# Will this change to a Trainium2 kernel pass its check?

The kernel runs 3 model parts in a row (gemma1b, dsv2, olmo1) on the 8 cores of one Trainium2 chip. It is written with Tile and Bass and kept as a source tree under src/, which a build step joins into one file. The check builds it, runs it in the instruction-level simulator with the race detector on, and compares the outputs with a reference. The source before the change passes.

## The change

~~~diff
--- a/src/gemma1b/finish.py
+++ b/src/gemma1b/finish.py
@@ -1,7 +1,7 @@
 from src.common.consts import Batch
 from src.common.kit import ALU, F32, I32
 from src.common.norms import squares, token_scale
-from src.common.ops import act_copy, tt, turn
+from src.common.ops import act_copy, copy, tt, turn
 from src.gemma1b.config import EACH, KT
 from src.gemma1b.mlp import total
 from src.gemma1b.out import norm_end, norm_room, norm_start, own
@@ -26,21 +26,33 @@
     a = token_scale(k, norm_room(k, g)[0], ready, scale, 2048, bank, ones)
     k.m["yr", g] = k.exchange.gather(sb[f"yr{g}"].bitcast(I32)[:].rearrange("p r a b -> p r (a b)"), src.bitcast(I32)[:].rearrange("p a b -> p (a b)"),
                                       "R p f -> S p R f", after=[a, k.m["y0b", g]])
-def turn_rows(k, g, banks):
-    sb, done, before = k.sb, [], k.m.get("y0 read")
-    k.pe.wait(k.m["y0b", g])
+def _turn(k, n, src, out, banks):
+    done = []
     for b, k0, k1 in ((banks[0], 0, 5), (banks[1], 5, 9)):
         k.pe.wait(k.banks.free[b])
         for kt in range(k0, k1):
-            t = turn(k, k.banks.turn(b, EACH, 128, 128 * (kt - k0)), y0_of(k, g)[:, kt, :], k.c["ident"], mark=kt == k1 - 1)
-        k.act.wait(t, before)
-        e = k.banks.free[b] = act_copy(k, sb["y0_tok"][:, 128 * k0 : 128 * k1], k.banks.turn(b, EACH, 128 * (k1 - k0)))
+            t = turn(k, k.banks.turn(b, n, 128, 128 * (kt - k0)), src[:, kt, :], k.c["ident"], mark=kt == k1 - 1)
+        k.act.wait(t)
+        e = k.banks.free[b] = act_copy(k, out[:, 128 * k0 : 128 * k1], k.banks.turn(b, n, 128 * (k1 - k0)))
         done.append(e)
+    return done
+def spread_rows(k, g):
+    k.pool.wait(k.m["yr", g], k.m["up done", 2], k.pool.last)
+    out = k.sb[f"y0_side{g}"][:].rearrange("p k (r t) -> p r k t", r=8)
+    k.m["y0 side", g] = copy(k.pool, out, k.sb[f"yr{g}"][:, :, 0:9, :])
+def turn_all_rows(k, g, banks):
+    k.pe.wait(k.m["y0 side", g])
+    k.act.wait(k.m["up done", 2])
+    done = _turn(k, 128, k.sb[f"y0_side{g}"], k.sb[f"y0_rows{g}"], banks)
+    k.m["rows", f"y0_{g}"] = k.stream.load(k.rows[f"y0_{g}"][:, :], k.sb[f"y0_rows{g}"][:], done)
+def turn_rows(k, g, banks):
+    sb = k.sb
+    k.pe.wait(k.m["y0b", g])
+    done = _turn(k, EACH, y0_of(k, g), sb["y0_tok"], banks)
     k.act.wait(done)
     batch = Batch(k, k.act, f"y0_own{g}")
-    batch.load(k.y0_own[EACH * g : EACH * g + EACH, :], sb["y0_tok"][:])
+    batch.load(k.y0_own[:, :], sb["y0_tok"][:])
     k.m["y0 read"] = batch.mark()
-    k.m.setdefault("y0 own", []).append(k.m["y0 read"])
 def send_rows(k):
-    k.m["rows", "y0"] = k.exchange.gather(k.rows["y0"][:, :, :], k.y0_own[:, :], after=k.m["y0 own"])
+    k.m["rows", "y0_2"] = k.exchange.gather(k.rows["y0_2"][:, :, :], k.y0_own[:, :], after=[k.m["y0 read"]])
 
--- a/src/gemma1b/plan.py
+++ b/src/gemma1b/plan.py
@@ -7,6 +7,7 @@
         ("w_q", [128, 9, 256], BF), ("w_o", [128, 2, 1152], BF),
         *((f"w_{way}{a}", [128, 8, 9, 16 - 8 * a], BF) for way in ("src", "dst") for a in (0, 1)))
     row("B", 0, ("w_gate", [128, KT * FF + PAD], BF), ("w_up", [128, KT * FF + PAD], BF), ("w_down", [128, 7, 1152], BF))
+    row("B", 0, *((f"y0_side{g}", [128, KT, 128], BF) for g in (0, 1)), *((f"y0_rows{g}", [128, 1152], BF) for g in (0, 1)))
     row("C", 22656, ("junk", [128, 3, 1152], BF), ("x48", [48, 1152], BF))
     at = row("D", 0, ("mask", [128, 2, 384], BF), ("cos", [128, 3, 128], BF), ("sin", [128, 3, 128], BF), ("head_gains", [1, 512], BF),
              ("ck", [128, 3, 256], F32), ("sk", [128, 3, 256], F32), ("cq", [128, 2, 256], F32), ("sq", [128, 2, 256], F32),
--- a/src/main.py
+++ b/src/main.py
@@ -19,18 +19,19 @@
     gemma_plan.place(k)
     dsv2_plan.place(k)
     olmo1_plan.place(k)
-    shapes = {"y0": [8, 48, 1152], "y1_0": [128, 8, 256], "y1_1a": [128, 8, 128], "y1_1b": [128, 8, 128], "y2": [48, 8, 256]}
-    rows = k.rows = {name: nc.dram_tensor(f"rows_{name}", shape, BF, addr_space="Shared") for name, shape in shapes.items()}
-    k.y0_own = nc.dram_tensor("y0_own", [48, 1152], BF)
+    shapes = {"y0_0": [128, 1152], "y0_1": [128, 1152], "y0_2": [8, 16, 1152], "y1_0": [128, 8, 256], "y1_1a": [128, 8, 128],
+              "y1_1b": [128, 8, 128], "y2": [48, 8, 256]}
+    space = lambda name: {} if name in ("y0_0", "y0_1") else {"addr_space": "Shared"}
+    rows = k.rows = {name: nc.dram_tensor(f"rows_{name}", shape, BF, **space(name)) for name, shape in shapes.items()}
+    k.y0_own = nc.dram_tensor("y0_own", [16, 1152], BF)
     done = {}
     with tc.tile_critical(name="all", done=done):
         schedule.run(k)
         done.update(k.finished.done())
     store = lambda out, in_: nc.sync.dma_start(out=out, in_=in_, cond=k.sp_pid == 0, max_dma_last_dim=2304)
-    for g in range(3):
-        for c in (0, 576):
-            out = outs[0][128 * g : 128 * g + 128, c : c + 576].rearrange("(r i) d -> r i d", r=8)
-            store(out, rows["y0"][:, 16 * g : 16 * g + 16, c : c + 576])
+    for g in (0, 1):
+        store(outs[0][128 * g : 128 * g + 128, :], rows[f"y0_{g}"][:, :])
+    store(outs[0][256:384, :], rows["y0_2"].rearrange("r i d -> (r i) d"))
     store(outs[1][0:128, :], rows["y1_0"].rearrange("p r c -> p (r c)"))
     store(outs[2][:, :], rows["y2"].rearrange("p r c -> p (r c)"))
     halves = outs[1][128:256, :].rearrange("p (r i c) -> p i r c", r=8, i=2)
--- a/src/phases/dsv2.py
+++ b/src/phases/dsv2.py
@@ -44,6 +44,7 @@
     attend.turn_probs(k, 0, 1, 3)
     attend.mix(k, 0, 0, 6)
     attend.mix(k, 0, 1, 7)
+    finish.spread_rows(k, 0)
 def second_half(k):
     gemma1b_down(k, 2)
     lift_half(k, 1, (4, 5, 0, 1))
@@ -53,8 +54,9 @@
     attend.scores(k, 1, 1, 5)
     out.send(k, 0, 2)
     mlp.zero_rows(k)
+    finish.spread_rows(k, 1)
     attend.softmax(k, 1, (4, 5))
-    finish.turn_rows(k, 0, (0, 1))
+    finish.turn_all_rows(k, 0, (0, 1))
     finish.start(k, 2, 6)
     finish.end(k, 2, 7)
     attend.turn_probs(k, 1, 0, 2)
@@ -67,5 +69,5 @@
     stream_for_mlp(k, 1)
     second_half(k)
     stream_for_mlp(k, 2)
-    finish.turn_rows(k, 1, (2, 3))
+    finish.turn_all_rows(k, 1, (2, 3))
 
--- a/src/phases/last.py
+++ b/src/phases/last.py
@@ -24,7 +24,7 @@
     project.prepare(k)
     down(0, 0, 1, 2, 3, banks=(5, 6, 7, 5))
     out.send(k, 1, 4)
-    k.m["kT free"] = k.m["up done", 2]
+    k.m["kT free"] = [k.m["up done", 2], k.m["rows", "y0_0"], k.m["rows", "y0_1"]]
     inputs.load_keys(k, 0, k.m["query", 1, 1])
     for i in range(3):
         inputs.load_projection(k, i, k.m["down 1", 2])
@@ -63,7 +63,7 @@
     turn_keys(k, (6, 7), 8, 9, 10, 11)
     inputs.load_values(k, 0, k.m["keys read", 2])
     rows.rows(k, 0, 5)
-    for name in ("y0", "y1_0"):
+    for name in ("y0_0", "y0_1", "y0_2", "y1_0"):
         k.finished.output(k.sp, name)
     attend.scores(k, 0, 96, 4)
     up(2, 3)
~~~

## Review

Row B at offset 0 starts with w_gate, w_up and w_down, and the new tiles y0_side and y0_rows are placed in row B from the same offset 0. This look asks which other placements in src/ use row B or any row, and where row itself is defined.

~~~text
$ grep -rnE 'row\("[A-Z]"|def row|def at\b|"[ABCD]", |KT =|KT,|FF =|PAD =|OWN =|EACH =|GROUPS =' src
src/olmo1/plan.py:4:    row("B", 0, ("o_kT", [128, 96, 128], BF), ("o_w", [128, 3, 16, 256], BF))
src/olmo1/plan.py:5:    row("C", 0, ("o_keys", [128, 2, 32, 128], BF))
src/olmo1/plan.py:6:    at = row("C", 0, ("o_v0", [128, 64, 128], BF), ("y1T", [128, 8, 2, 48], BF), ("o_c", [128, 16, 48], BF), ("o_sq", [128, 16, 48], BF),
src/olmo1/plan.py:9:    row("D", 36864, ("o_v1", [128, 16, 128], BF))
src/olmo1/plan.py:10:    at = row("D", 46272, ("o_v2", [128, 16, 128], BF), ("o_wo", [128, 16, 256], BF))
src/olmo1/plan.py:12:    at = row("D", 40960, ("o_e", [96, 128], F32), ("o_p", [96, 128], BF), ("o_pT", [128, 96], BF), ("o_qk", [128, 4, 48], BF),
src/olmo1/plan.py:15:    row("D", 25600, ("o_cg", [128, 16, 48], BF))
src/olmo1/plan.py:16:    row("D", 31232, ("o_s", [128, 96], F32))
src/olmo1/out.py:12:def rows(k, bank):
src/gemma1b/config.py:1:TOKENS, D, HEAD, FF = 384, 1152, 256, 864
src/gemma1b/config.py:2:KT = 9
src/gemma1b/config.py:3:OWN = 48
src/gemma1b/config.py:8:PAD = 128 * 7 - FF
src/gemma1b/config.py:10:GROUPS, EACH = 3, 16
src/gemma1b/inputs.py:5:from src.gemma1b.config import FF, GROUPS, HIDDEN, KT, PAD, PARTS, WINDOW
src/gemma1b/turn_x.py:4:from src.gemma1b.config import EPS, KT, OWN
src/gemma1b/plan.py:2:from src.gemma1b.config import EACH, FF, GROUPS, KT, OWN, PAD
src/gemma1b/plan.py:6:    row("A", 0, ("x_tok", [128, 3, 1152], BF), ("xT", [128, 9, 384], BF), ("w_k", [128, 9, 256], BF), ("w_v", [128, 9, 256], BF),
src/gemma1b/plan.py:9:    row("B", 0, ("w_gate", [128, KT * FF + PAD], BF), ("w_up", [128, KT * FF + PAD], BF), ("w_down", [128, 7, 1152], BF))
src/gemma1b/plan.py:10:    row("C", 22656, ("junk", [128, 3, 1152], BF), ("x48", [48, 1152], BF))
src/gemma1b/plan.py:11:    at = row("D", 0, ("mask", [128, 2, 384], BF), ("cos", [128, 3, 128], BF), ("sin", [128, 3, 128], BF), ("head_gains", [1, 512], BF),
src/gemma1b/plan.py:16:    at = row("D", at, ("mixT", [128, 2, 192], BF), ("cos_q", [128, 2, 128], BF), ("sin_q", [128, 2, 128], BF))
src/gemma1b/plan.py:18:    at = row("D", 32768, ("xo", [128, KT, OWN], BF), ("x1", [128, KT, OWN], F32), ("nsq", [128, KT, OWN], BF), ("yg", [128, KT, OWN], F32))
src/gemma1b/plan.py:20:        at = row("D", at, (f"h_src{g}", [128, KT, EACH], BF), (f"yr_src{g}", [128, KT + 2, EACH], BF))
src/gemma1b/plan.py:21:    at = row("D", at, ("y0_tok", [16, 1152], BF))
src/gemma1b/plan.py:24:        row("D", BLOCK * g + 4096, (f"y_src{g}", [128, 8, KT, EACH], BF), (f"y_dst{g}", [128, 8, KT, EACH], BF))
src/gemma1b/plan.py:25:    row("D", BLOCK * 2, ("hT2", [128, 8, KT, EACH], BF), ("hid2", [128, 7, 128], BF), ("gate2", [128, 7, 128], BF))
src/gemma1b/plan.py:26:    at = row("D", 43712, *((f"hT{g}", [128, 8, KT, EACH], BF) for g in (0, 1)), *((f"hid{g}", [128, 7, 128], BF) for g in (0, 1)),
src/gemma1b/out.py:5:from src.gemma1b.config import D, EACH, KT, OWN
src/gemma1b/out.py:52:    y = k.banks.acc(y_bank, 128, 2 * KT * 8 * count).rearrange("p (r k g t) -> p g k t r", r=2, k=KT, g=count)
src/gemma1b/out.py:54:    gain = k.g["g_a2"].unsqueeze(2).unsqueeze(3).to_broadcast([128, KT, EACH // 2, 2])
src/common/arena.py:27:    def row(self, zone, at, *items):
src/common/ops.py:27:def rowmax(k, out, a):
src/common/softmax.py:3:def row_softmax(k, name, parts, scale):
src/dsv2/config.py:1:TOKENS, D, FF = 256, 2048, 684
src/dsv2/config.py:6:PAD = 128 * 6 - FF
src/dsv2/config.py:7:GROUPS = ((0, 48), (48, 80), (128, 128))
src/dsv2/rows.py:2:def rows(k, tile, bank, tiles=(0, 1)):
src/dsv2/plan.py:5:    row("C", 0, ("d_wq", [128, 9, 384], BF), ("d_wkv", [128, 9, 192], BF), ("d_lift", [128, 4, 512], BF), ("d_wo", [128, 16, 256], BF),
src/dsv2/plan.py:7:    at = row("C", 24704, ("d_wq_raw", [128, 16, 384], BF), ("d_wkv_raw", [128, 16, 192], BF))
(55 lines in all)
~~~

The other user of row B is o_kT and o_w in src/olmo1/plan.py line 4, also at offset 0. Which lines of src/ place or touch yr, w_gate, w_up, o_kT and "up done"?

~~~text
$ grep -rnE 'yr\{|"yr|w_gate|w_up\b|o_kT|up done|kT free|y0 side|y0_tok|y0 own|y0_own|"y0|rows\["y0|y0b|y0 read' src
src/olmo1/project.py:38:    dve.wait(k.m["o_qkv"], k.m["o_scale"], k.m["y0 read"])
src/olmo1/plan.py:4:    row("B", 0, ("o_kT", [128, 96, 128], BF), ("o_w", [128, 3, 16, 256], BF))
src/olmo1/attend.py:5:    k.pe.wait(k.m["o_q"], k.m["o_kT"], k.banks.free[bank] if first == 0 else None)
src/olmo1/attend.py:7:        k.m["o_S"] = mm(k, k.banks.acc(bank, 128, 1, pair), k.sb["o_kT"][:, slot(pair), :], k.sb["o_q"][:, pair : pair + 1], True, True, mark=pair == last - 1)
src/olmo1/keys.py:10:    out, src = sb["o_kT"][:, pair : pair + 8, :].rearrange("p a s -> p (a s)"), k.banks.turn(bank, 128, 1024)
src/olmo1/keys.py:12:    lane.wait(t, k.m["kT free"])
src/olmo1/keys.py:14:    k.m.setdefault("o_kT", []).append(e)
src/main.py:10:        "gemma1b_w_q": (None, HEADS), "gemma1b_w_o": (HEADS, None), "gemma1b_w_gate": (None, ALL), "gemma1b_w_up": (None, ALL), "gemma1b_w_down": (ALL, None),
src/main.py:12:        "dsv2_w_gate": (None, ALL), "dsv2_w_up": (None, ALL), "dsv2_w_down": (ALL, None),
src/main.py:22:    shapes = {"y0": [8, 48, 1152], "y1_0": [128, 8, 256], "y1_1a": [128, 8, 128], "y1_1b": [128, 8, 128], "y2": [48, 8, 256]}
src/main.py:24:    k.y0_own = nc.dram_tensor("y0_own", [48, 1152], BF)
src/main.py:33:            store(out, rows["y0"][:, 16 * g : 16 * g + 16, c : c + 576])
src/gemma1b/inputs.py:49:    for name in ("w_gate", "w_up"):
src/gemma1b/mlp.py:6:    for w, bank in zip(("w_gate", "w_up"), banks):
src/gemma1b/mlp.py:11:        if w == "w_gate":
src/gemma1b/mlp.py:19:    for w, bank, out in (("w_gate", banks[0], sb["gate2"]), ("w_up", banks[1], sb[f"hid{g}"])):
src/gemma1b/mlp.py:26:    k.m["up done", g] = t
src/gemma1b/plan.py:9:    row("B", 0, ("w_gate", [128, KT * FF + PAD], BF), ("w_up", [128, KT * FF + PAD], BF), ("w_down", [128, 7, 1152], BF))
src/gemma1b/plan.py:20:        at = row("D", at, (f"h_src{g}", [128, KT, EACH], BF), (f"yr_src{g}", [128, KT + 2, EACH], BF))
src/gemma1b/plan.py:21:    at = row("D", at, ("y0_tok", [16, 1152], BF))
src/gemma1b/finish.py:12:    return k.sb[f"yr_src{g}"][:, 0:9, :]
src/gemma1b/finish.py:18:    k.m["y0b", g] = tt(k.dve, y, yg, sb["x1"][:, :, own(g)], ALU.add)
src/gemma1b/finish.py:20:        k.m["y0 sq", g] = squares(k, y, k.m["y0b", g], sq)
src/gemma1b/finish.py:22:    sb, src = k.sb, k.sb[f"yr_src{g}"]
src/gemma1b/finish.py:24:    ready = [k.m["y0 sq", g], k.m["twos"]]
src/gemma1b/finish.py:27:    k.m["yr", g] = k.exchange.gather(sb[f"yr{g}"].bitcast(I32)[:].rearrange("p r a b -> p r (a b)"), src.bitcast(I32)[:].rearrange("p a b -> p (a b)"),
src/gemma1b/finish.py:28:                                      "R p f -> S p R f", after=[a, k.m["y0b", g]])
src/gemma1b/finish.py:30:    sb, done, before = k.sb, [], k.m.get("y0 read")
src/gemma1b/finish.py:31:    k.pe.wait(k.m["y0b", g])
src/gemma1b/finish.py:37:        e = k.banks.free[b] = act_copy(k, sb["y0_tok"][:, 128 * k0 : 128 * k1], k.banks.turn(b, EACH, 128 * (k1 - k0)))
src/gemma1b/finish.py:40:    batch = Batch(k, k.act, f"y0_own{g}")
src/gemma1b/finish.py:41:    batch.load(k.y0_own[EACH * g : EACH * g + EACH, :], sb["y0_tok"][:])
src/gemma1b/finish.py:42:    k.m["y0 read"] = batch.mark()
src/gemma1b/finish.py:43:    k.m.setdefault("y0 own", []).append(k.m["y0 read"])
src/gemma1b/finish.py:45:    k.m["rows", "y0"] = k.exchange.gather(k.rows["y0"][:, :, :], k.y0_own[:, :], after=k.m["y0 own"])
src/phases/last.py:27:    k.m["kT free"] = k.m["up done", 2]
src/phases/last.py:43:    inputs.load_values(k, 2, k.m["y0 read"])
src/phases/last.py:66:    for name in ("y0", "y1_0"):
src/phases/mlp.py:7:    inputs.load_up(k, "w_up", 1, 0, 9, k.m["hT", 0])
src/phases/attention.py:30:        inputs.load_up(k, "w_gate", 0, k0, k0 + 3)
(55 lines in all)
~~~

Zone B's other placements matter for the four new tiles. This look opens src/dsv2/plan.py: does DSV2 place any tile in zone B, and where do the yr tiles that spread_rows reads lie?

~~~text
$ cat -n src/dsv2/plan.py | sed -n '1,50p'
1	from src.common.kit import BF, F32
2	from src.dsv2.config import FF, GROUPS, PAD
3	def place(k):
4	    row = k.sb.row
5	    row("C", 0, ("d_wq", [128, 9, 384], BF), ("d_wkv", [128, 9, 192], BF), ("d_lift", [128, 4, 512], BF), ("d_wo", [128, 16, 256], BF),
6	        ("d_down", [128, 6, 2048], BF))
7	    at = row("C", 24704, ("d_wq_raw", [128, 16, 384], BF), ("d_wkv_raw", [128, 16, 192], BF))
8	    assert at <= k.sb.at["d_down"] + 5 * 4096
9	    row("A", 0, ("d_gate", [128, 16 * FF + PAD], BF), ("d_up", [128, 16 * FF + PAD], BF))
10	    at = row("D", 43712, *((f"yr{h}", [128, 8, 11, 16], BF) for h in (0, 1)),
11	             *((f"kvT{h}", [128, 512], BF) for h in (0, 1)), *((f"kv_src{h}", [128, 64], BF) for h in (0, 1)),
12	             *((f"k_raw{h}", [128, 128], BF) for h in (0, 1)))
13	    at = row("D", at, ("qn", [128, 2, 256], BF), ("q_raw", [128, 256], BF), ("q_rot", [128, 256], BF), ("d_t1", [128, 128], F32),
14	        ("d_t2", [128, 128], F32), ("d_cosT", [128, 256], BF), ("d_sinT", [128, 256], BF), ("d_mix_src", [128, 2, 128], BF),
15	        ("k_rot", [128, 256], BF), ("kn", [128, 2, 256], BF), ("fold", [128, 384], F32))
16	    assert k.sb.at["fold"] == 58304 and at <= 60096
17	    row("D", 56768, ("fold2", [128, 384], F32))
18	    row("D", 60096, ("x2", [128, 2, 256], F32))
19	    row("D", 0, ("lat_sq0", [128, 4, 128], BF), ("lat_r0", [128, 128], F32), ("d_prob0", [128, 2, 128], F32), ("d_probn0", [128, 2, 128], BF),
20	        ("d_probT0", [128, 2, 128], BF), ("d_v", [128, 2, 256], BF), ("d_mix0", [128, 8, 2, 128], BF))
21	    row("D", 8704, ("lat_sq1", [128, 4, 128], BF), ("lat_r1", [128, 128], F32), ("d_probn1", [128, 2, 256], BF), ("d_probT1", [128, 2, 256], BF))
22	    row("D", 13312, ("d_mix1", [128, 8, 2, 128], BF))
23	    row("D", 17408, ("xg1", [128, 8, 258], BF), ("d_prob1", [128, 2, 256], F32))
24	    row("D", 27136, ("xg0", [128, 8, 258], BF), ("xg_src", [128, 2, 258], BF))
25	    row("D", 12288, ("x2_sq", [128, 2, 256], BF))
26	    row("D", 0, ("r2", [128, 256], F32), ("d_a", [128, 6, 128], BF))
27	    row("D", 3584, ("y1_tok", [128, 2, 256], BF), *((f"d_hid{g}", [128, 6, n], BF) for g, (_, n) in enumerate(GROUPS)), ("y1b", [128, 2, 256], BF))
28	    row("D", 8704, *((f"d_y_src{g}", [128, 8, 2, n], BF) for g, (_, n) in enumerate(GROUPS)))
29	    for g, place_ in enumerate((58560, 43712, 32768)):
30	        row("D", place_, (f"d_y_dst{g}", [128, 8, 2, GROUPS[g][1]], BF))
~~~

The order of instructions on the engines decides the waits of the new code. This look opens src/phases/dsv2.py: where does turn_rows stand in the DSV2 phase?

~~~text
$ cat -n src/phases/dsv2.py | sed -n '1,75p'
1	from src.dsv2 import attend, inputs, lift, mlp, out, project
2	from src.gemma1b import finish
3	from src.gemma1b import mlp as g_mlp
4	from src.phases.mlp import gemma1b_down, late_end
5	def queries(k, g, banks):
6	    for part, bank in zip((2, 0, 1), banks):
7	        project.query_tile(k, g, part, bank)
8	    project.rotate_queries(k, g, banks[0])
9	def lift_half(k, g, banks):
10	    a, b, c, d = banks
11	    lift.latent_squares(k, g)
12	    lift.keys(k, g, 0, a)
13	    lift.keys(k, g, 1, b)
14	    lift.latent_scales(k, g, c)
15	    lift.values(k, g, d)
16	    lift.scale_keys(k, g, 0, a)
17	    lift.scale_keys(k, g, 1, b)
18	def stream_for_mlp(k, part):
19	    if part == 0:
20	        inputs.load_up(k, "gate", 0, [k.m["y", 0].ready, k.m["x1", 2], k.m["y_attn", 1]])
21	        inputs.load_up(k, "gate", 4, k.m["y", 1].ready)
22	        inputs.load_up(k, "gate", 8, k.m["yr", 1].ready)
23	    elif part == 1:
24	        inputs.load_tiles(k, "w_o", 0, 16, k.m["kvT", 0].ready)
25	        for name, k0 in (("gate", 12), ("up", 0), ("up", 4), ("up", 8)):
26	            inputs.load_up(k, name, k0)
27	        inputs.load_up(k, "up", 12, k.m["d_mix", 0])
28	    else:
29	        inputs.load_down(k, range(6), k.m["xg", 0])
30	def first_half(k):
31	    project.latents(k, 0, 4)
32	    late_end(k)
33	    project.rotate_keys(k, 0, 5)
34	    queries(k, 0, (5, 6, 7))
35	    g_mlp.late_product(k, 2)
36	    lift_half(k, 0, (4, 5, 2, 3))
37	    project.latents(k, 1, 0)
38	    attend.scores(k, 0, 0, 6)
39	    attend.scores(k, 0, 1, 7)
40	    attend.softmax(k, 0, (6, 7))
41	    project.rotate_keys(k, 1, 1)
42	    queries(k, 1, (5, 0, 1))
43	    attend.turn_probs(k, 0, 0, 2)
44	    attend.turn_probs(k, 0, 1, 3)
45	    attend.mix(k, 0, 0, 6)
46	    attend.mix(k, 0, 1, 7)
47	def second_half(k):
48	    gemma1b_down(k, 2)
49	    lift_half(k, 1, (4, 5, 0, 1))
50	    out.w_o(k, 0, 3)
51	    out.residual(k, 0, 3)
52	    attend.scores(k, 1, 0, 4)
53	    attend.scores(k, 1, 1, 5)
54	    out.send(k, 0, 2)
55	    mlp.zero_rows(k)
56	    attend.softmax(k, 1, (4, 5))
57	    finish.turn_rows(k, 0, (0, 1))
58	    finish.start(k, 2, 6)
59	    finish.end(k, 2, 7)
60	    attend.turn_probs(k, 1, 0, 2)
61	    attend.turn_probs(k, 1, 1, 3)
62	    attend.mix(k, 1, 0, 0)
63	    attend.mix(k, 1, 1, 1)
64	def dsv2_attention(k):
65	    stream_for_mlp(k, 0)
66	    first_half(k)
67	    stream_for_mlp(k, 1)
68	    second_half(k)
69	    stream_for_mlp(k, 2)
70	    finish.turn_rows(k, 1, (2, 3))
~~~

The last phase sets kT free and reports the outputs. This look opens src/phases/last.py: where does it call send_rows, use "up done" and load and turn the olmo1 keys?

~~~text
$ cat -n src/phases/last.py | sed -n '1,80p'
1	from src.common import act_tables
2	from src.common.warm import warm
3	from src.dsv2 import mlp, out, rows
4	from src.gemma1b import finish
5	from src.olmo1 import attend, inputs, project
6	from src.olmo1 import out as o_out
7	from src.phases.keys import turn_keys
8	from src.phases.mlp import UP
9	def dsv2_mlp_and_olmo1(k):
10	    up = lambda g, j: mlp.up_tile(k, g, j, UP[j % 2])
11	    def down(g, *quads, banks=(0, 1, 2, 3)):
12	        for n in quads:
13	            mlp.down(k, g, n // 2, n % 2, banks[n], n % 2 == 1)
14	    act_tables.use(k, "silu")
15	    out.start_scales(k, 0)
16	    warm(k, 5, 5)
17	    out.end_scales(k, 0, 5)
18	    for j in range(6):
19	        up(0, j)
20	    mlp.silu(k, 0)
21	    out.w_o(k, 1, 4)
22	    mlp.product(k, 0)
23	    out.residual(k, 1, 4)
24	    project.prepare(k)
25	    down(0, 0, 1, 2, 3, banks=(5, 6, 7, 5))
26	    out.send(k, 1, 4)
27	    k.m["kT free"] = k.m["up done", 2]
28	    inputs.load_keys(k, 0, k.m["query", 1, 1])
29	    for i in range(3):
30	        inputs.load_projection(k, i, k.m["down 1", 2])
31	    inputs.load_keys(k, 1, [k.m["kn", 1, 1], k.m["d_v", 1], k.m["d_out", 1]])
32	    up(1, 0), up(1, 1)
33	    turn_keys(k, (4, 5), 0, 1)
34	    up(1, 2), up(1, 3)
35	    turn_keys(k, (4, 5), 2, 3)
36	    inputs.load_keys(k, 2, k.m["keys read", 0])
37	    up(1, 4), up(1, 5)
38	    mlp.silu(k, 1)
39	    finish.turn_rows(k, 2, (4, 5))
40	    mlp.finish(k, 0, 6)
41	    project.send(k)
42	    inputs.load_wo(k, k.m["y1b", 0, 1])
43	    inputs.load_values(k, 2, k.m["y0 read"])
44	    inputs.load_values(k, 3, ())
45	    mlp.product(k, 1)
46	    out.start_scales(k, 1)
47	    down(1, 0, 1, 2, 3)
48	    finish.send_rows(k)
49	    out.end_scales(k, 1, 5)
50	    act_tables.use(k, "exp")
51	    up(2, 0)
52	    project.center(k, 4)
53	    up(2, 1)
54	    turn_keys(k, (6, 7), 4, 5)
55	    for i in range(3):
56	        project.project(k, i, 5)
57	    project.token_scales(k, 4)
58	    turn_keys(k, (6, 7), 6, 7)
59	    inputs.load_values(k, 1, k.m["keys read", 1])
60	    up(2, 2)
61	    project.rotate(k, 4, 5)
62	    mlp.finish(k, 1, 4)
63	    turn_keys(k, (6, 7), 8, 9, 10, 11)
64	    inputs.load_values(k, 0, k.m["keys read", 2])
65	    rows.rows(k, 0, 5)
66	    for name in ("y0", "y1_0"):
67	        k.finished.output(k.sp, name)
68	    attend.scores(k, 0, 96, 4)
69	    up(2, 3)
70	    attend.turn_scores(k, 4, 5, 6)
71	    attend.softmax(k, 5, 6)
72	    up(2, 4)
73	    up(2, 5)
74	    attend.turn_probs(k, 5, 6)
75	    act_tables.use(k, "silu")
76	    mlp.silu(k, 2)
77	    mlp.product(k, 2)
78	    attend.mix(k, 0, 96, 4)
79	    down(2, 0, 1, 2, 3)
80	    o_out.w_o(k, 4)
~~~

yr0 and yr1 lie in zone D from byte 43712, where d_y_dst1 and o_v2 also lie; "up done" is set in src/gemma1b/mlp.py line 26. The hazards are the w_gate and o_kT bytes under the new tiles, yr overwritten early, and the stream counts. "up done" at index 2 is what the new pool and ACT waits use to guard w_gate's bytes. This look opens src/gemma1b/mlp.py: which matmul does the mark t at line 26 stand for, and do any w_gate readers follow it?

~~~text
$ cat -n src/gemma1b/mlp.py | sed -n '1,70p'
1	from src.common.kit import ACT, ALU
2	from src.common.ops import act_copy, activate, copy, mm, tt
3	from src.gemma1b.config import EACH, FF, HIDDEN, KT
4	def up_tile(k, g, j, banks):
5	    sb, pe, (h0, size), slot = k.sb, k.pe, HIDDEN[j], j % 2
6	    for w, bank in zip(("w_gate", "w_up"), banks):
7	        pe.wait(k.m["hT", g], k.m[w, int(j > 3)], k.m["pad"], k.banks.free[bank])
8	        for kt in range(KT):
9	            t = mm(k, k.banks.acc(bank, 128, 128), sb[w][:, FF * kt + h0 : FF * kt + h0 + 128], sb[f"hT{g}"][:, :, kt, :],
10	                   kt == 0, kt == KT - 1, mark=kt == KT - 1)
11	        if w == "w_gate":
12	            k.act.wait(t, k.m.get(("act1 free", slot)))
13	            a = k.banks.free[bank] = activate(k, sb["act1"][0:size, slot, :], k.banks.acc(bank, size, 128), ACT.Gelu_apprx_tanh)
14	    k.dve.wait(a, t)
15	    e = tt(k.dve, sb[f"hid{g}"][0:size, j, :], sb["act1"][0:size, slot, :], k.banks.acc(banks[1], size, 128), ALU.mult)
16	    k.banks.free[banks[1]] = k.m["act1 free", slot] = k.m["hid", g, j] = e
17	def late_tile(k, g, j, banks):
18	    sb, (h0, size) = k.sb, HIDDEN[j]
19	    for w, bank, out in (("w_gate", banks[0], sb["gate2"]), ("w_up", banks[1], sb[f"hid{g}"])):
20	        k.pe.wait(k.m["hT", g], k.banks.free[bank])
21	        for kt in range(KT):
22	            t = mm(k, k.banks.acc(bank, 128, 128), sb[w][:, FF * kt + h0 : FF * kt + h0 + 128], sb[f"hT{g}"][:, :, kt, :],
23	                   kt == 0, kt == KT - 1, mark=kt == KT - 1)
24	        k.dve.wait(t)
25	        k.m["late", g] = k.banks.free[bank] = copy(k.dve, out[0:size, j, :], k.banks.acc(bank, size, 128))
26	    k.m["up done", g] = t
27	LATE = ((slice(0, 128), slice(0, 6)), (slice(0, HIDDEN[-1][1]), slice(6, 7)))
28	def late_gelu(k, g):
29	    k.act.wait(k.m["late", g])
30	    for rows, tiles in LATE:
31	        k.m["late gelu"] = activate(k, k.sb["gate2"][rows, tiles, :], k.sb["gate2"][rows, tiles, :], ACT.Gelu_apprx_tanh)
32	def late_product(k, g):
33	    sb = k.sb
34	    k.dve.wait(k.m["late gelu"])
35	    for rows, tiles in LATE:
36	        hid = sb[f"hid{g}"][rows, tiles, :]
37	        e = tt(k.dve, hid, sb["gate2"][rows, tiles, :], hid, ALU.mult)
38	    for j in range(len(HIDDEN)):
39	        k.m["hid", g, j] = e
40	def down_part(k, g, c, bank, on_act):
41	    sb, pe = k.sb, k.pe
42	    y = k.banks.acc(bank, 128, 384).rearrange("p (m s t) -> p m s t", m=3, s=8)
43	    pe.wait(k.m["w_down"], k.banks.free[bank])
44	    for m in range(3 * c, 3 * c + 3):
45	        for j, (_, size) in enumerate(HIDDEN):
46	            pe.wait(k.m["hid", g, j])
47	            t = mm(k, k.banks.acc(bank, 128, 128, 128 * (m - 3 * c)), sb["w_down"][0:size, j, 128 * m : 128 * m + 128], sb[f"hid{g}"][0:size, j, :],
48	                   j == 0, j == 6, mark=j == 6)
49	    lane = k.act if on_act else k.dve
50	    lane.wait(t)
51	    out = sb[f"y_src{g}"][:, :, 3 * c : 3 * c + 3, :].rearrange("p s m t -> p m s t")
52	    e = k.banks.free[bank] = act_copy(k, out, y) if on_act else copy(k.dve, out, y)
53	    k.m["y part", g, c] = e
54	    if c == 2:
55	        k.m["down 1", g] = t
56	        k.m["y", g] = k.exchange.scatter(sb[f"y_dst{g}"][:], sb[f"y_src{g}"][:], "R p S k t -> S p R k t", after=[k.m["y part", g, i] for i in range(3)])
57	def total(k, g, bank):
58	    y = k.banks.acc(bank, 128, KT * EACH)
59	    k.pe.wait(k.m["y", g], k.banks.free[bank])
60	    for r in range(8):
61	        t = mm(k, y, k.c["ident"], k.sb[f"y_dst{g}"][:, r, :, :], r == 0, r == 7, mark=r == 7)
62	    return y.rearrange("p (k t) -> p k t", k=KT), t
~~~

spread_rows uses k.pool.wait, and the change stores y0_rows through k.stream.load. This look opens src/common/kit.py: where are these helpers defined?

~~~text
$ cat -n src/common/kit.py | sed -n '1,80p'
1	from concourse import mybir
2	from src.common.arena import Arena
3	from src.common.banks import Banks
4	from src.common.exchange import Exchange
5	from src.common.finished import Finished
6	from src.common.lanes import Lane
7	from src.common.stream import Stream
8	BF = mybir.dt.bfloat16
9	F32 = mybir.dt.float32
10	I32 = mybir.dt.int32
11	ALU = mybir.AluOpType
12	ACT = mybir.ActivationFunctionType
13	X = mybir.AxisListType.X
14	class Kit:
15	    def __init__(self, tc, ins, outs):
16	        self.tc, self.nc, self.ins, self.outs = tc, tc.nc, ins, outs
17	        nc = tc.nc
18	        self.pe = Lane(tc, nc.tensor, "pe")
19	        self.act = Lane(tc, nc.scalar, "act")
20	        self.dve = Lane(tc, nc.vector, "dve")
21	        self.pool = Lane(tc, nc.gpsimd, "pool")
22	        self.sp = Lane(tc, nc.sync, "sp")
23	        self.banks = Banks(nc)
24	        self.sb = Arena(nc)
25	        self.stream = Stream(self)
26	        self.exchange = Exchange(self)
27	        self.finished = Finished(self)
28	        self.m = {}
29	        self.g = {}
30	        self.c = {}
31	    def read_core_index(self):
32	        nc = self.nc
33	        self.sp_pid, self.pool_pid = nc.sync.partition_id(), nc.gpsimd.partition_id()
34	        self.pe_parity, self.dve_pid = nc.tensor.partition_id() % 2, nc.vector.partition_id()
~~~

late_tile sets "up done" at its last w_up matmul for each j, and only the value after the last j covers w_gate. late_end comes from src/phases/mlp.py according to the imports in src/phases/dsv2.py. This look asks where the remaining late tiles and late_end stand in src/phases/mlp.py.

~~~text
$ cat -n src/phases/mlp.py | sed -n '60,90p'
60	    late(k, 3)
61	    finish.send(k, 1, 4)
62	    for j in (7, 8):
63	        fold.fold_tile(k, "wq", j)
64	def late_end(k):
65	    act_tables.use(k, "gelu")
66	    for j in (4, 5, 6):
67	        late(k, j)
68	    mlp.late_gelu(k, 2)
69	    act_tables.use(k, "exp")
~~~

The change stores y0_rows to DRAM through k.stream.load rather than Batch. This look opens src/common/stream.py: which queue does load use, how many semaphores does it own, and how does it reuse them at depth 16?

~~~text
$ cat -n src/common/stream.py | sed -n '1,40p'
1	from src.common.lanes import Mark
2	def tiles(dram, k0, k1, p=128):
3	    return dram[p * k0 : p * k1, :].rearrange("(k p) c -> p k c", p=p)
4	class Stream:
5	    def __init__(self, k, depth=16):
6	        self.k, self.depth, self.count = k, depth, 0
7	        self.ring = [k.tc.alloc_semaphore(f"stream{i}") for i in range(depth)]
8	    def load(self, out, in_, after=(), run=None):
9	        sp = self.k.sp
10	        sp.wait(after)
11	        turn, slot = divmod(self.count, self.depth)
12	        self.count += 1
13	        if turn:
14	            sp.wait(Mark(self.ring[slot], 16 * turn))
15	        sp.eng.dma_start(out=out, in_=in_, **({"max_dma_last_dim": run} if run else {})).then_inc(self.ring[slot], 16)
16	        return Mark(self.ring[slot], 16 * (turn + 1))
~~~

A load's mark is a ring count, and late_end's last late tile is j 6, so "up done" covers every earlier PE matmul. The list of yr users was cut short. Which lines of src/dsv2 touch yr, and is any of them a write that would change what spread_rows copies?

~~~text
$ grep -rnE 'yr|pool|"up done|"y0' src/dsv2
src/dsv2/inputs.py:7:    batch = Batch(k, k.pool, "dsv2_small")
src/dsv2/inputs.py:23:    k.pool.wait(after)
src/dsv2/inputs.py:25:        k.m["d_pad"] = k.pool.done(k.nc.gpsimd.memset(k.sb[name][:, 16 * FF : 16 * FF + PAD], 0.0))
src/dsv2/inputs.py:28:        k.pool.wait(k.pool.last)
src/dsv2/inputs.py:29:        k.m["d_down zeros"] = k.pool.done(k.nc.gpsimd.memset(k.sb["d_down"][rows, 5, :], 0.0))
src/dsv2/mlp.py:14:            k.pool.wait(k.pool.last)
src/dsv2/mlp.py:15:            k.m["d_zeros"] = k.pool.done(k.nc.gpsimd.memset(k.sb[f"d_hid{g}"][rows, 5, :], 0.0))
src/dsv2/project.py:6:    return k.sb[f"yr{g}"][:, :, 0:9, :]
src/dsv2/project.py:8:    return k.sb[f"yr{g}"].bitcast(F32)[:].rearrange("p r a b -> p r (a b)")[:, :, 72:88]
src/dsv2/project.py:11:    k.pe.wait(k.m["yr", g], k.m["d_wkv"], k.banks.free[bank])
src/dsv2/project.py:16:    k.dve.wait(t, k.m["yr", g])
src/dsv2/project.py:26:    k.pe.wait(k.m["yr", g], k.m["d_wq"], k.banks.free[bank])
src/dsv2/project.py:30:    k.dve.wait(t, k.m["yr", g])
src/dsv2/plan.py:10:    at = row("D", 43712, *((f"yr{h}", [128, 8, 11, 16], BF) for h in (0, 1)),
src/dsv2/fold.py:29:    k.pool.wait(k.m["dsv2_small"])
src/dsv2/fold.py:32:            k.m["wide"] = copy(k.pool, _wide(k)[:, at, i], k.sb[f"d_{name}"][:, i, :].unsqueeze(1).to_broadcast([128, 4, 32]))
src/dsv2/attend.py:32:        k.m["d_mix", g] = k.exchange.gather(sb[f"d_mix{g}"][:], sb["d_mix_src"][:], "R p h t -> S p R h t", after=[e, k.m["y0b", 2] if g else None])
src/dsv2/out.py:20:        x = sb[f"yr{g}"][:, :, bass.ds((k.dve_pid * 2 + m) % YT, 1), :]
src/dsv2/out.py:34:    before = [k.m["y0b", 2]] if g else []
src/dsv2/out.py:44:    k.pool.wait(a, k.pool.last)
src/dsv2/out.py:45:    k.m["x2_scale", g] = tt(k.pool, scale[:], total[:], sb["minus_half"][:], ALU.pow)
~~~

o_kT starts at byte 0 of zone B, as does the row of the new tiles. This look opens src/olmo1/keys.py: which lanes write o_kT in turn_quarter, from which pair, and do all those writes pass through the wait on "kT free"?

~~~text
$ cat -n src/olmo1/keys.py | sed -n '1,40p'
1	from src.common.ops import act_copy, copy, turn
2	from src.olmo1.config import CHUNK, PLACES
3	def turn_quarter(k, chunk, part, bank, on_act):
4	    sb = k.sb
5	    k.pe.wait(k.m["keys", chunk], k.banks.free[bank])
6	    for i in range(8):
7	        t = turn(k, k.banks.turn(bank, 128, 128, 128 * i), sb["o_keys"][:, chunk % PLACES, 8 * part + i, :], k.c["ident"], mark=i == 7)
8	    k.m["keys read", chunk] = t
9	    pair = CHUNK * chunk + 8 * part
10	    out, src = sb["o_kT"][:, pair : pair + 8, :].rearrange("p a s -> p (a s)"), k.banks.turn(bank, 128, 1024)
11	    lane = k.act if on_act else k.dve
12	    lane.wait(t, k.m["kT free"])
13	    e = k.banks.free[bank] = act_copy(k, out, src) if on_act else copy(k.dve, out, src)
14	    k.m.setdefault("o_kT", []).append(e)
~~~

turn_quarter guards each o_kT write with "kT free". src/dsv2/out.py lines 20, 34 and 44 touch yr, "y0b" and pool.last. This look asks whether residual writes yr, and whether the steps of send order the xg gather after the earlier spread_rows copies.

~~~text
$ cat -n src/dsv2/out.py | sed -n '1,60p'
1	import concourse.bass as bass
2	from src.common.kit import ALU, F32, I32, X
3	from src.common.norms import over_tokens, squares
4	from src.common.ops import copy, mm, ts, tt
5	from src.dsv2.config import EPS, YT
6	def _cols(g):
7	    return slice(128 * g, 128 * g + 128)
8	def w_o(k, g, bank):
9	    sb = k.sb
10	    k.pe.wait(k.m["d_mix", g], k.m["loaded", "d_wo"], k.banks.free[bank])
11	    for m in (0, 1):
12	        for j in range(16):
13	            k.m["d_out", g] = mm(k, k.banks.acc(bank, 128, 128, 128 * m), sb["d_wo"][:, j, 128 * m : 128 * m + 128],
14	                                 sb[f"d_mix{g}"][:, j // 2, j % 2, :], j == 0, j == 15, mark=j == 15)
15	def residual(k, g, bank):
16	    sb, dve = k.sb, k.dve
17	    shape = lambda a: a.rearrange("p (r o t) -> p r o t", r=8, o=1)
18	    dve.wait(k.m["d_out", g], k.m["gains"])
19	    for m in (0, 1):
20	        x = sb[f"yr{g}"][:, :, bass.ds((k.dve_pid * 2 + m) % YT, 1), :]
21	        a = tt(dve, shape(sb["x2"][:, m, _cols(g)]), shape(k.banks.acc(bank, 128, 128, 128 * m)), x, ALU.add)
22	    k.banks.free[bank] = k.m["x2", g] = a
23	    dve.wait(a)
24	    e = tt(dve, sb["xg_src"][:, g, 0:256].rearrange("p (m t) -> p m t", m=2), sb["x2"][:, :, _cols(g)], over_tokens(k.g["d_m"], 128), ALU.mult)
25	    k.m["xg_src", g] = e
26	    k.m["x2_sq", g] = squares(k, sb["x2"][:, :, _cols(g)], a, sb["x2_sq"][:, :, _cols(g)])
27	def send(k, g, bank):
28	    sb = k.sb
29	    k.pe.wait(k.m["x2_sq", g], k.m["ones"], k.banks.free[bank])
30	    for m in (0, 1):
31	        t = mm(k, k.banks.acc(bank, 128, 1), sb["x2_sq"][:, m, _cols(g)], sb["ones"][:, 0:1], m == 0, m == 1, mark=m == 1)
32	    k.dve.wait(t)
33	    a = k.banks.free[bank] = copy(k.dve, sb["xg_src"].bitcast(F32)[:, g, 128:129], k.banks.acc(bank, 128, 1))
34	    before = [k.m["y0b", 2]] if g else []
35	    k.m["xg", g] = k.exchange.gather(sb[f"xg{g}"].bitcast(I32)[:], sb["xg_src"].bitcast(I32)[:, g, :], "R p c -> S p R c", after=[a, k.m["xg_src", g], *before])
36	def start_scales(k, g):
37	    sb = k.sb
38	    total, scale = sb.tiny(f"x2_total{g}", [128, 1], F32), sb.tiny(f"x2_scale{g}", [128, 1], F32)
39	    k.dve.wait(k.m["xg", g])
40	    parts = sb[f"xg{g}"].bitcast(F32)[:, :, 128:129].rearrange("p r c -> p c r")
41	    a = k.dve.done(k.nc.vector.tensor_reduce(out=total[:], in_=parts, axis=X, op=ALU.add))
42	    k.dve.wait(a)
43	    a = ts(k.dve, total[:], total[:], 1.0 / 2048, ALU.mult, EPS, ALU.add)
44	    k.pool.wait(a, k.pool.last)
45	    k.m["x2_scale", g] = tt(k.pool, scale[:], total[:], sb["minus_half"][:], ALU.pow)
46	def end_scales(k, g, bank):
47	    sb, scale = k.sb, k.sb[f"x2_scale{g}"]
48	    k.pe.wait(k.m["x2_scale", g], k.m["ident_f"], k.banks.free[bank])
49	    t = mm(k, k.banks.acc(bank, 128, 128), scale[:].to_broadcast([128, 128]), sb["ident_f"][:], True, True, mark=True)
50	    k.dve.wait(t)
51	    k.m["r2", g] = k.banks.free[bank] = copy(k.dve, sb["r2"][:, _cols(g)], k.banks.acc(bank, 128, 128))
~~~

residual only reads yr, and xg 1 goes out after spread_rows in program order. Zone B holds only the rows of gemma1b and olmo1. The 16-row gather stays open and is weighed as such. Does the changed kernel pass the check?

## Verdict

1. Groups 0 and 1 are now copied from the gathered yr, turned whole and stored locally; group 2 alone is gathered, from 16 rows.
2. Zone B: y0_side and y0_rows fill bytes 0 to 9216 (4 x 2304) inside w_gate. Late tile 6 (phases/mlp.py 64-67) sets "up done" at mlp.py 26, before both spreads; pool and ACT wait for it.
3. The same bytes become o_kT. keys.py 12 waits for "kT free" on both lanes, now with both stores, which follow the turns and copies.
4. yr0 starts at D 43712, under d_y_dst1; o_v2 (from 46272) overlaps yr0 and yr1. PE waits for "y0 side" before w_o 1, so xg 1 leaves after the spreads. load_values 2 waits for "y0 read", first set at last.py 39, behind turn_all_rows on ACT; load_values 3 follows it on SP (last.py 43-44).
5. Ring: stream.py 13-14 orders slot reuse. Program order gives no cycle.
6. Values: yr is only read in the dsv2 lines found; column 16r+t becomes row 16r+t, as the old store did.
7. Open: limits for the 16-row DRAM gather; its form is unchanged, so refusal is unlikely. The o_kT reuse weighs most, and it is guarded.

Forecast: passes.

## The check

~~~text
tile_stack_gemma1b_dsv2_olmo1.py: 47 modules, 1875 lines
Relative error of output 0 in the simulator: 5.175e-03
Relative error of output 1 in the simulator: 6.809e-03
Relative error of output 2 in the simulator: 7.753e-03
1 passed
~~~

## What the pass rests on

The changed kernel passed, with relative errors of 5.175e-03, 6.809e-03 and 7.753e-03. The new "kT free" marks guard y0_rows until both stores have read it. Which lines of the simulator say how the race detector orders a DMA's read against later accesses, and whether DMAs of one queue are ordered?

~~~text
$ grep -rnE 'race.*(queue|dma|DMA)|(queue|dma|DMA).*race|RaceCondition|FIFO' lib/concourse
(library or docs, not printed)
~~~

Which pages describe the race detector and the order of DMAs in one queue?

~~~text
$ grep -rnE '[Rr]ace detector|RaceCondition|same (queue|ring).*(order|complete)|DMAs?.*(out of order|in order|unordered)' docs
(library or docs, not printed)
~~~

docs/trainium-docs/engines/05-dma-engines.md line 425 bears on this: for descriptors that share both the queue and the SDMA engine, once a later one completes, the earlier ones have finished reading but need not have finished writing; nothing orders DMAs across the 16 engines. That could order the store reads of y0_rows even without "kT free". What does the race detector stub at lib/concourse/race_detector.pyi, in its lines 55 to 134, say of this?

~~~text
$ cat -n lib/concourse/race_detector.pyi | sed -n '55,134p'
(library or docs, not printed)
~~~

This look asks which lines of the stub relate queue order, reads that finished and unordered DMA accesses to RaceCondition.

~~~text
$ grep -rnE 'queue|finished reading|ring|in order|uninitialized|potentially' lib/concourse/race_detector.pyi
(library or docs, not printed)
~~~

"kT free" may have a second cover; the pool wait for "up done" likely has one in the d_mix gather too. Does the check fail when PE's wait for "y0 side" in turn_all_rows alone is taken away?

In turn_all_rows the PE wait for "y0 side" orders the transposes, which read y0_side, after the pool copy in spread_rows that writes it. Without it the bank waits remain, and in the lines read they carry no pool mark of this copy. The copy has likely ended before PE gets there, so the bytes should be present, and the race detector should report the unordered write by pool and read by PE.

~~~diff
--- a/src/gemma1b/finish.py
+++ b/src/gemma1b/finish.py
@@ -41,7 +41,6 @@
     out = k.sb[f"y0_side{g}"][:].rearrange("p k (r t) -> p r k t", r=8)
     k.m["y0 side", g] = copy(k.pool, out, k.sb[f"yr{g}"][:, :, 0:9, :])
 def turn_all_rows(k, g, banks):
-    k.pe.wait(k.m["y0 side", g])
     k.act.wait(k.m["up done", 2])
     done = _turn(k, 128, k.sb[f"y0_side{g}"], k.sb[f"y0_rows{g}"], banks)
     k.m["rows", f"y0_{g}"] = k.stream.load(k.rows[f"y0_{g}"][:, :], k.sb[f"y0_rows{g}"][:], done)
~~~

The check likely fails with a data race: RaceCondition on y0_side0 between the pool copy of spread_rows and a PE transpose of turn_all_rows for group 0, without a deadlock or a build refusal.

~~~text
tile_stack_gemma1b_dsv2_olmo1.py: 47 modules, 1874 lines
E   concourse.bass_interp.WorkerRaceCondition: Worker process crashed during simulation: 2 (exit code 1), 3 (exit code 1), 4 (exit code 1), 6 (exit code 1)
E   Worker 2 raised bass_rust.RaceCondition: Single-core race (core 1)
E   READ(timed_kernel/y0_side0_107) without proper synchronization with prior op WRITE(timed_kernel/y0_side0_107) which is Pool instruction #55, but this READ is only synchronized with Pool instructions through #53.
E   Prior Instruction I-2129 :  PL TensorCopy wait:S[lane_pool]>=28 out=[dt.bfloat16@timed_kernel/y0_side0_107_set:[[1152, 128], [16, 8], [128, 9], [1, 16]]] in=[dt.bfloat16@timed_kernel/yr0_167_set:[[1408, 128], [176, 8], [1, 144]]]  update:S[lane_pool]++1 layer=timed_kernel
E   Current Instruction I-2353 :  PE Matmult out=[dt.bfloat16@bank0_set:[[1024, 128], [1, 128]]] in=[dt.bfloat16@timed_kernel/ident_248_set:[[128, 128], [1, 128]], dt.bfloat16@timed_kernel/y0_side0_107_set:[[1152, 128], [1, 128]]] start_tensor_calc=True stop_tensor_calc=True is_transpose=True tile_size=(128, 128) tile_position=(0, 0)  layer=timed_kernel
E   Prior WRITE AP: PhysicalAccessPattern(ap=[[1152, 128], [16, 8], [128, 9], [1, 16]], offset=0, dtype=dt.bfloat16, dynamic_ap_info=None, memref='timed_kernel/y0_side0_107', memsetref='timed_kernel/y0_side0_107_set', shape_register=None, bass_ap=None)
E   Current READ AP: PhysicalAccessPattern(ap=[[1152, 128], [1, 128]], offset=0, dtype=dt.bfloat16, dynamic_ap_info=None, memref='timed_kernel/y0_side0_107', memsetref='timed_kernel/y0_side0_107_set', shape_register=None, bass_ap=None)
E   Shadow view of prior WRITE:1198
E   Shadow view of current READ:504
E   Prior Instruction Traceback:
E     File "test_sim_stack_gemma1b_dsv2_olmo1.py", line 1161, in test_tile_stack_gemma1b_dsv2_olmo1
E       _rtest()
E     File "test_sim_stack_gemma1b_dsv2_olmo1.py", line 867, in test_tile_stack_gemma1b_dsv2_olmo1
E       _ret = tile_stack_gemma1b_dsv2_olmo1_kernel(tc, ins, outs)
E     File "src/main.py:29, in tile_stack_gemma1b_dsv2_olmo1_kernel
E       schedule__run(k)
E     File "src/schedule.py:6, in schedule__run
E       phases_dsv2__dsv2_attention(k)
E     File "src/phases/dsv2.py:68, in phases_dsv2__dsv2_attention
E       phases_dsv2__first_half(k)
E     File "src/phases/dsv2.py:47, in phases_dsv2__first_half
E       gemma1b_finish__spread_rows(k, 0)
E     File "src/gemma1b/finish.py:42, in gemma1b_finish__spread_rows
E       k.m["y0 side", g] = common_ops__copy(k.pool, out, k.sb[f"yr{g}"][:, :, 0:9, :])
E     File "src/common/ops.py:26, in common_ops__copy
E       return lane.done(lane.eng.tensor_copy(out=out, in_=a))
E   Current Instruction Traceback:
E     File "test_sim_stack_gemma1b_dsv2_olmo1.py", line 1161, in test_tile_stack_gemma1b_dsv2_olmo1
E       _rtest()
E     File "test_sim_stack_gemma1b_dsv2_olmo1.py", line 867, in test_tile_stack_gemma1b_dsv2_olmo1
E       _ret = tile_stack_gemma1b_dsv2_olmo1_kernel(tc, ins, outs)
E     File "src/main.py:29, in tile_stack_gemma1b_dsv2_olmo1_kernel
E       schedule__run(k)
E     File "src/schedule.py:6, in schedule__run
E       phases_dsv2__dsv2_attention(k)
E     File "src/phases/dsv2.py:70, in phases_dsv2__dsv2_attention
E       phases_dsv2__second_half(k)
E     File "src/phases/dsv2.py:59, in phases_dsv2__second_half
E       gemma1b_finish__turn_all_rows(k, 0, (0, 1))
E     File "src/gemma1b/finish.py:45, in gemma1b_finish__turn_all_rows
...
E     File "src/common/ops.py:6, in common_ops__turn
E       inst = k.nc.tensor.transpose(out, in_, ident)
E   caused by RuntimeError: in instruction I-2353: OpDebugInfo(OpDebugInfoData { op_name: None, tensorizer_id: None, filename: Some("tile_stack_gemma1b_dsv2_olmo1.py"), lineno: Some(285), bass_funcname: Some("common_ops__turn"), kernel_name: Some("test_tile_stack_gemma1b_dsv2_olmo1:timed_kernel"), 
E   (The other workers' errors are in this exception's `raised`, and on stderr.)
1 failed
~~~

## Why

In src/gemma1b/finish.py, spread_rows copies yr into y0_side on pool, and turn_all_rows makes PE wait for that copy's mark, "y0 side", before transposing. With that line the check passed. With it removed, the check ended in RaceCondition: PE's read of y0_side0 was synchronized with Pool instructions only through #53, while the copy was #55. The runs do not isolate the other guards: the "up done" waits before w_gate's bytes are reused, the two stores added to "kT free" before o_kT is written there, or the order that protects yr.

In these runs, PE's transposes of a tile written by another engine held when PE waited for that write's mark, and those of y0_side0 raced when that wait was gone; the earlier turn_rows likewise had PE wait for "y0b", DVE's mark on the tile it transposed.

Read before the verdict: src/dsv2/plan.py:1-50, src/phases/dsv2.py:1-75, src/phases/last.py:1-80, src/gemma1b/mlp.py:1-70, src/common/kit.py:1-80, src/phases/mlp.py:60-90, src/common/stream.py:1-40, src/olmo1/keys.py:1-40, src/dsv2/out.py:1-60.
